# Will this change to a Trainium2 kernel pass its check?

The kernel runs 3 model parts in a row (lintf, moonenc, read2) on the 8 cores of one Trainium2 chip. It is written with Tile and Bass and kept as a source tree under src/, which a build step joins into one file. The check builds it, runs it in the instruction-level simulator with the race detector on, and compares the outputs with a reference. The source before the change passes.

## The change

~~~diff
--- a/src/lintf/front.py
+++ b/src/lintf/front.py
@@ -75,5 +75,9 @@
     with exchange.meet(e, [e.sb("mix_r")]) as cc:
         n = section(e, loads, n)
         exchange.scatter(cc, e.sb("mix_r")[:], e.sb("mixT")[:], "R p (S t) -> S p R t")
+        with e.tc.tile_critical(name="probe", done={(e.sem("probe"), 1): []}):
+            for k in range(1, 9):
+                e.pool.wait_ge(cc.sems[0].sem, 2 * k)
+            e.pool.nop().then_inc(e.sem("probe"), 1)
     return n
 
~~~

## Review

The diff adds a critical section named probe at the end of a function in src/lintf/front.py, where the Pool engine waits on cc.sems[0] for 2 to 16 after exchange.scatter. What does the surrounding function do, and which imports and sections precede the hunk?

~~~text
$ cat -n src/lintf/front.py | sed -n '1,80p'
1	from concourse import mybir
2	from src.common import evac, exchange, stream, warm
3	from src.lintf import attend, norm_in, project, qkv
4	def section(e, loads, n):
5	    s, sb = e.sem, e.sb
6	    done = {
7	        (s("in_vec"), 2): [sb(k)[:] for k in ("ga", "ba", "bq", "bk")],
8	        (s("in_ln"), 12): [sb("in_st")[:]],
9	        (s("in_rstd"), 12): [sb("power")[:]],
10	        (s("in_hn"), 6): [sb("in_mv")[:], *(sb(f"x{g}")[:] for g in range(3))],
11	        (s("in_tp"), 3): [sb(f"hn{i}")[:] for i in range(6)],
12	        (s("in_hT_v"), 2): [e.pairs[0][:], sb("vec")[:]], (s("in_hT_a"), 3): [e.pairs[0][:], sb("vec")[:]],
13	        (s("in_qk_ps"), 3): [sb("wq")[:], sb("wk")[:]],
14	        (s("in_v_ps"), 3): [sb("hT")[:], sb("wv")[:]],
15	        (s("in_xb"), 1): [sb("x_own")[:], sb("row")[:], sb("xb")[:]],
16	        (s("in_elu"), 6): [sb("vec")[:]],
17	        (s("in_qk"), 3): [sb("elu0")[:], sb("elu1")[:], sb("vec")[:], e.pairs[0][:], e.pairs[3][:]],
18	        (s("in_v"), 3): [sb("bv")[:], e.pairs[0][:], e.pairs[3][:]],
19	        (s("in_s_ps"), 12): [sb("qz")[:], sb("kT")[:]],
20	        (s("in_s0"), 6): [e.pairs[2][:], sb("mask3")[:]], (s("in_s1"), 6): [e.pairs[2][:], sb("mask3")[:]],
21	        (s("in_mix"), 3): [*(sb(f"sT{g}{h}")[:] for g in (0, 1) for h in (0, 1)), sb("vaug")[:]],
22	        (s("in_mixn"), 9): [sb("den")[:]],
23	        (s("in_mix_tp"), 3): [sb("mixn")[:]],
24	        (s("in_mixT"), 3): [sb("mixT")[:], e.pairs[1][:]],
25	        (s("in_spare"), 1): [sb("spare")[:]],
26	    }
27	    with e.tc.tile_critical(name="lintf_front", done=done):
28	        e.pool.memset(sb("vaug")[:, :, :, 64:65], 1.0).then_inc(s("in_one"), 1)
29	        e.pool.memset(sb("qz")[:], 0.0).then_inc(s("in_one"), 1)
30	        for eng in (e.pe, e.dve):
31	            eng.wait_ge(s("in_one"), 2)
32	        e.sp.wait_ge(s("in_qk_ps"), 1)
33	        n = stream.feed(e, done, loads, n)
34	        warm.claim(e, done, 7)
35	        warm.fill(e, 7, 20)
36	        evac.table(e, mybir.ActivationFunctionType.Exp).then_inc(s("in_spare"), 1)
37	        norm_in.stats(e, 0)
38	        norm_in.stats(e, 1)
39	        norm_in.vectors(e, 0)
40	        for i in range(2, 6):
41	            norm_in.normalize(e, i - 2)
42	            norm_in.stats(e, i)
43	        norm_in.normalize(e, 4)
44	        norm_in.normalize(e, 5)
45	        norm_in.vectors(e, 1)
46	        project.prepare(e)
47	        norm_in.flip(e, 0)
48	        norm_in.evacuate(e, 0)
49	        norm_in.flip(e, 1)
50	        norm_in.evacuate(e, 1)
51	        warm.fill(e, 7, 5)
52	        qkv.project(e, 0)
53	        qkv.soften(e, 0)
54	        qkv.activate(e, 0)
55	        norm_in.flip(e, 2)
56	        norm_in.evacuate(e, 2)
57	        qkv.project(e, 1)
58	        qkv.soften(e, 1)
59	        qkv.activate(e, 1)
60	        qkv.project(e, 2)
61	        qkv.soften(e, 2)
62	        attend.scores(e, 0)
63	        qkv.activate(e, 2)
64	        attend.scores(e, 1)
65	        attend.mix(e, 0)
66	        attend.scores(e, 2)
67	        attend.turn(e, 0)
68	        attend.mix(e, 1)
69	        attend.turn(e, 1)
70	        attend.mix(e, 2)
71	        attend.turn(e, 2)
72	        warm.fill(e, 7, 10, last=True)
73	    return n
74	def run(e, loads, n):
75	    with exchange.meet(e, [e.sb("mix_r")]) as cc:
76	        n = section(e, loads, n)
77	        exchange.scatter(cc, e.sb("mix_r")[:], e.sb("mixT")[:], "R p (S t) -> S p R t")
78	    return n
~~~

The function run in src/lintf/front.py opens exchange.meet on mix_r, runs section, then calls exchange.scatter inside the with block; the probe section would come after scatter and before meet closes. What do meet and scatter in src/common/exchange.py do, and which sems does cc hold?

~~~text
$ cat -n src/common/exchange.py | sed -n '1,60p'
1	ALL = [list(range(8))]
2	def meet(e, outs, sems=1, stream=None):
3	    return e.tc.collective(replica_groups=ALL, shared_outs=[o[:] for o in outs], sems=sems, stream=stream)
4	def gather(cc, out, src, pattern, slot=0):
5	    n = cc.remote_dma_broadcast_einops(out, src, remote_sem=cc.sems[slot], repeat=pattern)
6	    cc.wait_inc(cc.sems[slot], n, acquire=[out])
7	def scatter(cc, out, src, pattern, slot=0, block=False):
8	    n = cc.remote_dma_broadcast_einops(out, src, remote_sem=cc.sems[slot], rearrange=pattern)
9	    cc.wait_inc(cc.sems[slot], n, acquire=[out], block_collective=block)
~~~

In src/common/exchange.py, meet returns tc.collective with one semaphore slot by default, and scatter issues a remote broadcast on cc.sems[0] and then cc.wait_inc for n with acquire of the output. Where does lib/concourse define collective, wait_inc and remote_dma_broadcast_einops?

~~~text
$ grep -rnE 'def (collective|wait_inc|remote_dma_broadcast|remote_dma_broadcast_einops|tile_critical)|class .*Collective|remote_sem' lib/concourse
(library or docs, not printed)
~~~

The grep in lib/concourse listed a TileCollectiveContext subclass in kernels/custom_comms/quad_alltoall.py line 736 but was cut before the class itself and its wait_inc. Where is TileCollectiveContext defined, and where are its wait_inc and the fields of its sems (including a plain .sem)?

~~~text
$ grep -rnE 'class (TileCollectiveContext|MonotonicSemaphore|TileCollective)|def (wait_inc|inc_expected|sync_wait|collective|wait_expected|wait_ge)\b' lib/concourse
(library or docs, not printed)
~~~

The grep placed TileCollectiveContext at lib/concourse/tile.py line 603 with wait_inc at 727, collective at 2266, and MonotonicSemaphore in bass_core_rust.pyi line 919. When does wait_inc emit its wait and its expected count, and is the remote broadcast triggered at once or deferred to the exit of the context?

~~~text
$ cat -n lib/concourse/tile.py | sed -n '690,769p'
(library or docs, not printed)
~~~

Besides wait_inc in lib/concourse/tile.py, the earlier grep pointed to the stub of MonotonicSemaphore at bass_core_rust.pyi line 919. Does a monotonic semaphore keep a value that grows over uses, with a sem attribute, and how does its wait_inc compare the value?

~~~text
$ cat -n lib/concourse/bass_core_rust.pyi | sed -n '910,965p'
(library or docs, not printed)
~~~

Lines 727 to 768 of lib/concourse/tile.py say wait_inc announces a count and by default executes nothing itself (a wait on a kept semaphore always executes); the stub says a monotonic semaphore is not cleared while a BIR kernel runs and its sem is a method, but the handle type of cc.sems is CollectiveSemaphoreHandle. Hazards now open: ambiguous increments for the counts 2 to 14, a starting count other than zero, Pool order before the send, and refusal of the raw wait. Where do the libraries state the rules for each?

~~~text
$ grep -rnE 'CollectiveSemaphoreHandle(:|\(|\b.*class)|class CollectiveSemaphore|[Ss]emaphore race|SemaphoreRace|different increments|ambiguous|unordered (inc|sem)|settled_slots|raw wait' lib/concourse
(library or docs, not printed)
~~~

The stub of MonotonicSemaphore did not decide the order of the probe relative to the sends or what other collectives share the slot. Which places in src open a collective, call scatter or gather, or use the slot argument, and does any src line already wait on a collective semaphore directly?

~~~text
$ grep -rnE 'exchange\.(meet|scatter|gather)|tc\.collective|\.sems|tile_critical|probe|def sem\b|semaphore' src
src/common/stream.py:11:    with e.tc.tile_critical(name=label, done=done):
src/common/consts.py:5:    with e.tc.tile_critical(name="consts", done={(s, 5): [ident[:], mask[:], e.sb("power")[:]]}):
src/common/consts.py:15:    with e.tc.tile_critical(name="ones", done={(s, 3): [e.sb("m_vaug")[:], e.sb("m_h2T")[:], e.sb("m_qkT")[:]]}):
src/common/consts.py:22:    with e.tc.tile_critical(name="zeros", done={(s, 12): [e.sb(f"tabT{k}")[:] for k in range(12)]}):
src/common/env.py:7:        self.base, self.placed, self.sems = nc.sbuf_base + 31 & ~31, {}, {}
src/common/env.py:14:    def sem(self, name):
src/common/env.py:16:        if name not in self.sems:
src/common/env.py:17:            self.sems[name] = self.tc.alloc_semaphore(name)
src/common/env.py:18:        return self.sems[name]
src/common/exchange.py:3:    return e.tc.collective(replica_groups=ALL, shared_outs=[o[:] for o in outs], sems=sems, stream=stream)
src/common/exchange.py:5:    n = cc.remote_dma_broadcast_einops(out, src, remote_sem=cc.sems[slot], repeat=pattern)
src/common/exchange.py:6:    cc.wait_inc(cc.sems[slot], n, acquire=[out])
src/common/exchange.py:8:    n = cc.remote_dma_broadcast_einops(out, src, remote_sem=cc.sems[slot], rearrange=pattern)
src/common/exchange.py:9:    cc.wait_inc(cc.sems[slot], n, acquire=[out], block_collective=block)
src/moonenc/handover.py:14:    with exchange.meet(e, [sb("m_hT_all")], stream="features") as cc:
src/moonenc/handover.py:15:        with e.tc.tile_critical(name="handover", done=done):
src/moonenc/layer.py:23:    with exchange.meet(e, [sb("m_mix_r")]) as cc:
src/moonenc/layer.py:24:        with e.tc.tile_critical(name="moon_attend", done=done):
src/moonenc/layer.py:52:        exchange.scatter(cc, sb("m_mix_r")[:], sb("m_mixT")[:], "R p (S t) -> S p R t", block=True)
src/moonenc/layer.py:71:    with exchange.meet(e, [got]) as cc:
src/moonenc/layer.py:72:        with e.tc.tile_critical(name="moon_block", done=done):
src/moonenc/layer.py:94:            exchange.gather(cc, got[:], out[:], "R p f -> S p R f")
src/moonenc/layer.py:99:    exchange.gather(cc, e.sb("m_hT_all")[:].rearrange("p c (r t) -> p c r t", r=8), e.sb("m_hT")[:], "R p c t -> S p c R t")
src/read2/down.py:31:    with e.tc.tile_critical(name="read_down", done=done):
src/read2/readout.py:89:    with e.tc.tile_critical(name="read_out", done=done):
src/read2/merge.py:15:    with e.tc.tile_critical(name="read_merge", done=done):
src/read2/gate.py:45:    with e.tc.tile_critical(name="read_gate", done=done):
src/read2/run.py:5:    with exchange.meet(e, [sb("r_hidT_all")]) as cc:
src/read2/run.py:7:        exchange.gather(cc, sb("r_hidT_all")[:], sb("r_hidT")[:], "R p m t -> S p R m t")
src/read2/run.py:11:    with exchange.meet(e, [sb("r_o"), sb("r_mls"), y0_all], sems=3) as cc:
src/read2/run.py:12:        exchange.gather(cc, y0_all[:, :], sb("y0")[:], "R p c -> S (R p) c", slot=2)
src/read2/run.py:16:        exchange.gather(cc, sb("r_mls")[:], sb("r_ml")[:], "R p k -> S p R k", slot=1)
src/read2/run.py:17:        exchange.gather(cc, sb("r_o")[:], sb("r_send")[:], "R p f -> S p R f")
src/lintf/mlp.py:40:    with exchange.meet(e, [sb("yr0"), sb("yr1")], sems=2) as cc:
src/lintf/mlp.py:41:        with e.tc.tile_critical(name="lintf_mlp", done=done):
src/lintf/mlp.py:47:            exchange.scatter(cc, sb(f"yr{k}")[:], sb(f"yT{k}")[:], "R p S c t -> S p R c t", slot=k)
src/lintf/project.py:61:    with exchange.meet(e, [sb("h2T_a0"), sb("h2T_a1")], sems=2) as cc:
src/lintf/project.py:62:        with e.tc.tile_critical(name="lintf_project", done=done):
src/lintf/project.py:76:            exchange.gather(cc, sb(f"h2T_a{k}")[:], sb("h2T")[:, k], "R p c t -> S p R c t", slot=k)
src/lintf/front.py:27:    with e.tc.tile_critical(name="lintf_front", done=done):
(42 lines in all)
~~~

The grep over src listed no direct wait on a collective semaphore before the change, and scatter in src/moonenc/layer.py line 52 uses block=True instead. The earlier grep over lib/concourse pointed to race_detector.pyi line 42 for SemaphoreRace and bass_primitives_rust.pyi line 48 for the handle. What do the pages in docs say of waits below a total and of slot counts raised by several cores?

~~~text
$ grep -rnE '[Ss]emaphore.?[Rr]ace|in either order|several (cores|senders|peers|engines|queues)|intermediate|partial (count|total)|multiple (producers|engines|queues|incre)|raised by|which increment|count(s)? of the (sends|arrivals)|alternate_barrier_sems|CollectiveSemaphoreHandle' docs
(library or docs, not printed)
~~~

The docs grep pointed to engines/05-dma-engines.md line 152, which says of a DMA counted by up to 16 engines that a count below 16 does not show what part of its data is there, and that with two DMAs in flight on one semaphore a wait meant for one can pass early on the other's increments; no detector rule was seen there. What does race_detector.pyi say, around its SemaphoreRace at line 42, of a wait with several increments, and of remote increments?

~~~text
$ cat -n lib/concourse/race_detector.pyi | sed -n '36,115p'
(library or docs, not printed)
~~~

Lines 36 to 115 of race_detector.pyi show that a SemaphoreRace class exists and that deliveries carry sender clocks, but not when it fires. Still open: which count the slot starts from, and what a wait that the kernel itself places on a slot does. The earlier grep placed collective at lib/concourse/tile.py line 2266; what does it say of slots and of their counts?

~~~text
$ cat -n lib/concourse/tile.py | sed -n '2266,2345p'
(library or docs, not printed)
~~~

Lines 2336 to 2345 of lib/concourse/tile.py show that the slots come from a ring shared by the context; the starting count was not shown and stays open. The other open hazard is Pool order: the probe could be placed before the send that brings the arrivals. The earlier grep placed tile_critical at tile_rust.pyi line 849; what does its stub say of order against earlier instructions and of waits inside?

~~~text
$ cat -n lib/concourse/tile_rust.pyi | sed -n '845,915p'
(library or docs, not printed)
~~~

The stub at tile_rust.pyi lines 849 to 855 gives the arguments of tile_critical and no order rule, so the Pool order of the probe and the starting count of the slot stay open. The weightiest hazard is the partial counts 2 to 14 on one semaphore fed by several senders. Does the check report that hazard, or one of the two left open?

## Verdict

1. The change adds, after exchange.scatter in run of src/lintf/front.py, a critical section in which Pool waits on cc.sems[0].sem for 2, 4 and so on to 16, then raises the semaphore probe to 1. Its done list names no tile.
2. Before, lines 8 and 9 of src/common/exchange.py sent slices of mixT into mix_r with cc.sems[slot] as remote semaphore and announced the whole count n through cc.wait_inc. By lib/concourse/tile.py lines 727 to 768 that marker, on a slot that is not a kept semaphore and without block_collective, executes nothing itself; later accesses by this core to mix_r, which acquire names and the peers write, wait for the announced arrivals.
3. Partial counts: line 1 of src/common/exchange.py puts cores 0 to 7 in one group, and meet takes one slot by default, so the sends of several cores raise the same semaphore. No line read orders one sender's increments against another's. A wait for 2 can then be met by whichever sender arrives first, so the detector likely reports a semaphore race (its class is at race_detector.pyi line 42; the rule was not shown). This weighs most.
4. Pool order: if Tile placed the probe before the send, each core would wait for ever. The stub of tile_critical does not decide it; open, weighed lower.
5. Starting count: slots come from a ring (tile.py line 2337); whether a slot starts at zero was not shown; open.
6. Memory: the probe touches no tile in the diff, so no bytes change hands there. Outcome: likely a semaphore race.

Forecast: semaphore race.

## The check

~~~text
tile_stack_lintf_moonenc_read2.py: 38 modules, 1355 lines
E   concourse.bass_interp.WorkerRaceCondition: Worker process crashed during simulation: 4 (exit code 1), 6 (exit code 1), 8 (exit code 1)
E   Worker 4 raised bass_rust.SemaphoreRace: Pool (I-731) waits for semaphore $114 collective_0_88 >= 2, which can be met by core 3 (I-722) (incremented it to 2) and also by core 5 (I-722) (incremented it to 6): on hardware the wait may pass after either.
E   (The other workers' errors are in this exception's `raised`, and on stderr.)
1 failed
~~~

## Finding the cause

The message answered the partial counts: core 3 took $114 collective_0_88 to 2 and core 5 took it to 6, and the wait for 2 can be met by either. The first increment reported reached 2. What total does the send return, and how is a slot's count kept? The earlier grep placed the handle at bass_primitives_rust.pyi line 48.

~~~text
$ cat -n lib/concourse/bass_primitives_rust.pyi | sed -n '40,80p'
(library or docs, not printed)
~~~

Lines 47 to 53 of the stub show that a slot only wraps a semaphore handle, with no starting count or total. The earlier grep placed remote_dma_broadcast_einops at lib/concourse/bass.py line 811. Does the send include the core itself, and what does its returned count comprise?

~~~text
$ cat -n lib/concourse/bass.py | sed -n '808,885p'
(library or docs, not printed)
~~~

Lines 811 to 846 of lib/concourse/bass.py pass the send to Rust and show no total. The total decides whether 16 is the complete count. What do the library and its stubs say of the value the broadcast returns for the receivers, and of its relation to the number of cores?

~~~text
$ grep -rnE 'def remote_dma_broadcast_einops|remote_sem_inc|recv_inc|(gains|gain|incremented|increments|raises|bumps) .*(remote_sem|by 2|per (peer|sender|source))|(2|two) (per|for each|from each) (peer|sender|core|source)|16 (increments|arrivals)' lib/concourse
(library or docs, not printed)
~~~

The grep pointed to lib/concourse/tile.py lines 952 to 1009, whose send returns the trigger's own receive count, and to rdh_ag_then_fold.py line 482, a wait_ge for what remote_sem_inc() of a trigger returns. The value itself was not printed. What does the docstring of that send say of the returned total, and does it reach the core that sends?

~~~text
$ cat -n lib/concourse/tile.py | sed -n '952,1012p'
(library or docs, not printed)
~~~

Line 1009 of lib/concourse/tile.py answered half: the send returns the receive count to wait for, without printing its value or whether the sender counts among the receivers. Using that returned total avoids both unknowns. Does the kernel pass when Pool's probe waits once, for the total that scatter already announces, rather than for eight counts from 2 to 16?

The message names a wait of Pool (I-731) for $114 collective_0_88 >= 2, which core 3 (I-722, to 2) and core 5 (I-722, to 6) can both meet. Line 8 of src/common/exchange.py sends on cc.sems[slot] from the cores of ALL, line 1, and their arrivals on one receiver are not ordered with each other. Line 9 announces only the whole count n. The added loop in run of src/lintf/front.py waits for 2 * k, so its first wait, for 2, is a partial count that either of the two named senders can satisfy. The wait thus says nothing of which slice landed. One wait for n needs the increments of the whole set. The cure returns n from scatter and waits for that, and keeps Pool's wait for the arrivals and the probe semaphore.

~~~diff
--- a/src/common/exchange.py
+++ b/src/common/exchange.py
@@ -7,4 +7,5 @@
 def scatter(cc, out, src, pattern, slot=0, block=False):
     n = cc.remote_dma_broadcast_einops(out, src, remote_sem=cc.sems[slot], rearrange=pattern)
     cc.wait_inc(cc.sems[slot], n, acquire=[out], block_collective=block)
+    return n
 
--- a/src/lintf/front.py
+++ b/src/lintf/front.py
@@ -74,10 +74,9 @@
 def run(e, loads, n):
     with exchange.meet(e, [e.sb("mix_r")]) as cc:
         n = section(e, loads, n)
-        exchange.scatter(cc, e.sb("mix_r")[:], e.sb("mixT")[:], "R p (S t) -> S p R t")
+        total = exchange.scatter(cc, e.sb("mix_r")[:], e.sb("mixT")[:], "R p (S t) -> S p R t")
         with e.tc.tile_critical(name="probe", done={(e.sem("probe"), 1): []}):
-            for k in range(1, 9):
-                e.pool.wait_ge(cc.sems[0].sem, 2 * k)
+            e.pool.wait_ge(cc.sems[0].sem, total)
             e.pool.nop().then_inc(e.sem("probe"), 1)
     return n
 
~~~

The kernel likely passes: the one wait on Pool is for the complete count, so no smaller set of senders can meet it, and the report on $114 collective_0_88 should be gone. The remaining doubt is whether later uses of that slot are ordered after the probe.

~~~text
tile_stack_lintf_moonenc_read2.py: 38 modules, 1355 lines
Relative error of output 0 in the simulator: 3.109e-03
Relative error of output 1 in the simulator: 3.564e-03
Relative error of output 2 in the simulator: 8.972e-03
1 passed
~~~

The fix was run again with one part left out at a time (lines of the changed kernel):
- src/common/exchange.py:10: needed; without it: E   TypeError: expected ScalarInput (int | RuntimeValue | RegisterHandle | Register64Pair | RegisterHandles), got NoneType
- src/lintf/front.py:77: needed; without it: E   NameError: name 'total' is not defined
- src/lintf/front.py:79: needed; without it: E   concourse.bass_interp.WorkerRaceCondition: Worker process crashed during simulation: 3 (exit code 1), 4 (exit code 1), 8 (exit code 1)

## Why

The probe section added to src/lintf/front.py made Pool wait on cc.sems[0].sem for 2, 4 and so on to 16, while the send in scatter, line 8 of src/common/exchange.py, raises that slot from several cores. Worker 4 raised SemaphoreRace: the wait for collective_0_88 >= 2 could be met by core 3, which incremented it to 2, and also by core 5, which incremented it to 6. With one Pool wait for the total that scatter returns, the check passed; with the edit at line 79 left out, it failed with WorkerRaceCondition. The message names the wait for 2, so the runs do not isolate the counts 4 to 14.

In these runs, a series of Pool waits that began at a partial count of a slot raised by several cores failed, while the kernel without the probe and the one with a single wait for the whole count passed.

Read before the verdict: src/lintf/front.py:1-80, src/common/exchange.py:1-60, lib/concourse/tile.py:690-769, lib/concourse/bass_core_rust.pyi:910-965, lib/concourse/race_detector.pyi:36-115, lib/concourse/tile.py:2266-2345, lib/concourse/tile_rust.pyi:845-915.
